# Will this change to a Trainium2 kernel pass its check?

The kernel runs 3 model parts in a row (pythia, phi, minicpm) on the 8 cores of one Trainium2 chip. It is written with Tile and Bass and kept as a source tree under src/, which a build step joins into one file. The check builds it, runs it in the instruction-level simulator with the race detector on, and compares the outputs with a reference. The source before the change passes.

## The change

~~~diff
--- a/src/minicpm/config.py
+++ b/src/minicpm/config.py
@@ -20,7 +20,7 @@
 WQ_CUTS = Cuts(((0, 14), (14, 20)))
 WG_CUTS = Cuts(((0, 5), (5, 10), (10, 15), (15, 20)))
 WD_CUTS = Cuts((t, t + 1) for t in range(6))
-WD_EARLY = 3
+WD_EARLY = 2
 ROW_GC = 0
 ROW_COS = ROW_GC + C
 ROW_SIN = ROW_COS + 32
--- a/src/minicpm/loads.py
+++ b/src/minicpm/loads.py
@@ -39,10 +39,8 @@
     return _cut(k.lat[BL - 1], k.lat[BL - 1][:].rearrange("p t c -> p (t c)"), src, 4)
 def load_absorbed(k, after):
     w_uv = k.ins["w_uv"].rearrange("(p k) h e -> p (k h e)", p=P)
-    w_o = k.ins["w_o"].rearrange("(j q c) n -> q j (c n)", j=4, c=5)
     loads = _last_latents(k)[2:]
     loads += _cut(k.wuv, k.wuv[:].rearrange("p k h e -> p (k h e)"), w_uv, 5)
-    loads += [Load(k.wo, (k.wo[:, j].rearrange("p c n -> p (c n)"), w_o[:, j])) for j in range(4)]
     k.stream.run("absorbed", loads, after, FLIGHT)
 def load_main(k, after):
     gate_up = k.wg.loads(k.ins["w_gate"], k.ins["w_up"])
@@ -52,8 +50,10 @@
 def _down(k, tiles, first):
     src = k.ins["w_down"][0 : KT_F * P, :].rearrange("(p t) n -> p t n", p=P)
     return [Load(tile_, (tile_[:], src[:, t : t + 1])) for t, tile_ in enumerate(tiles, first)]
-def load_down_early(k, after):
-    k.stream.run("w_down_early", _down(k, k.wd_early, KT_F - WD_EARLY), after)
+def load_w_o(k, after):
+    w_o = k.ins["w_o"].rearrange("(j q c) n -> q j (c n)", j=4, c=5)
+    loads = [Load(k.wo, (k.wo[:, j].rearrange("p c n -> p (c n)"), w_o[:, j])) for j in range(4)]
+    k.stream.run("w_o", loads + _down(k, k.wd_early, KT_F - WD_EARLY), after)
 def load_down(k, after):
     k.wd = Sliced(WD_CUTS, [*k.wd_late, *k.wd_early])
     rest = Load(k.wdr, (k.wdr[:], k.ins["w_down"][KT_F * P :, :]))
--- a/src/minicpm/queries.py
+++ b/src/minicpm/queries.py
@@ -35,7 +35,6 @@
     _to_sequences(k, "kv", k.kvrecv, k.kvsend)
 def send_queries(k):
     _to_sequences(k, "queries", k.qrecv, k.qsend)
-    return k.exchange.cc.last_trigger
 def transpose_w_uk(k):
     for c in range(2):
         out = k.ps16[AT.w_uk[c]][0:HE, 0 : HL * P].rearrange("e (h c) -> e h c", c=P)
@@ -63,7 +62,7 @@
         by_hand(k, out, k.qt[64:96, B * h : B * h + B], k.rope[64:96, :], start=h == 0)
     for h, (n, _) in enumerate(where):
         copy(k, "va"[n], dst[:, h, 0:C], groups[h])
-    copy(k, "a", dst[:, :, C:ROW], k.ps[AT.rope][0:B, 0 : HL * ROT].rearrange("b (h r) -> b h r", r=ROT))
+    return copy(k, "a", dst[:, :, C:ROW], k.ps[AT.rope][0:B, 0 : HL * ROT].rearrange("b (h r) -> b h r", r=ROT))
 def receive_queries(k):
     ident = k.ident[0:B, 0:B]
     regions = [k.ps16[b][:, 0 : HL * B] for b in AT.received]
--- a/src/minicpm/weave.py
+++ b/src/minicpm/weave.py
@@ -43,11 +43,11 @@
     rms_to_columns(k)
     queries_to_sbuf(k)
     fill(2)
-    absorb_w_uk(k)
-    k.queries_left = send_queries(k)
+    k.queries_ready = absorb_w_uk(k)
+    send_queries(k)
     fill()
 def keys(k):
-    load_main(k, k.queries_left)
+    load_main(k, k.queries_ready)
     banks(k, 0, 1)
     k.kt = {}
     load_g_m(k)
--- a/src/schedule.py
+++ b/src/schedule.py
@@ -50,7 +50,7 @@
         arrived = phi_weave.out(phi, minicpm)
         fill = phi_down.last_chunk(phi)
         minicpm_weave.head(minicpm, phi, fill)
-        stage("minicpm.query", minicpm_loads.load_down_early, minicpm, arrived)
+        stage("minicpm.query", minicpm_loads.load_w_o, minicpm, arrived)
         phi.stream.flush(late=True)
         minicpm_weave.query(minicpm, fill)
         phi_down.send_rest(phi)
~~~

## Review

The diff moves the four w_o loads from load_absorbed to a new load_w_o, lowers WD_EARLY to 2 and gates load_main on a copy instead of a trigger. Where in src/ are wo, wd_early, wd_late, WD_EARLY, queries_left, last_trigger and load_down_early named?

~~~text
$ grep -rnE '\bwo\b|wd_early|wd_late|WD_EARLY|queries_left|last_trigger|load_down_early|load_absorbed|load_main|load_down\b' src
src/pythia/down.py:15:        filled=[*k.wdown, *k.wo, k.mixT, k.mixR, *k.hid],
src/pythia/plan.py:29:    live("attend", "down", hid=[[P, T]] * JT, wo=[[P, D]] * 3, wdown=[[P, D]] * JT)
src/schedule.py:48:        stage("phi.out", minicpm_loads.load_absorbed, minicpm, settled)
src/schedule.py:53:        stage("minicpm.query", minicpm_loads.load_down_early, minicpm, arrived)
src/common/exchange.py:45:                self.triggers.append(self.cc.last_trigger)
src/common/heads.py:52:    loads = [Load(k.wo[j], (k.wo[j][:], rows(own + j * P, P))) for j in range(2)]
src/common/heads.py:53:    rest = [(k.wo[2][0:REST, :], rows(own + 2 * P, REST))]
src/common/heads.py:55:        rest.append((k.wo[2][REST:P, :], rows((NQ + 2 * P) - own, REST)))
src/common/heads.py:56:    return [*loads, Load(k.wo[2], *rest)]
src/common/heads.py:74:                product(k.rest_of(i), k.wo[2])()
src/common/heads.py:75:    steps = [product(k.mixT[:, j, rows], k.wo[j], start=first and j == 0) for j in range(2)]
src/common/heads.py:78:            steps.append(owned if owns_rest else product(k.rest_of(i), k.wo[2]))
src/phi/down.py:28:    done = [k.hid, k.mixT, k.mixR, *k.wo, *k.wdown[j0:]]
src/phi/down.py:33:    parts, done = [(k.part[1], c) for c in chunks], [k.hid, k.mixT, k.mixR, *k.wo, *k.wdown]
src/phi/weave.py:9:from src.phi.loads import keep_residual, load_down, load_qkv, load_wo
src/phi/weave.py:23:    load_down(k)
src/phi/weave.py:58:    k.pool.memset(k.wo[2][REST:, :], 0.0)
src/phi/plan.py:37:    live("qk", "minicpm.query", wo=[[P, D]] * 3)
src/phi/loads.py:21:def load_down(k):
src/minicpm/mix.py:43:                w = k.wo[:, j, c, NL // 2 * half : NL // 2 * half + NL // 2]
src/minicpm/queries.py:38:    return k.exchange.cc.last_trigger
src/minicpm/config.py:23:WD_EARLY = 3
src/minicpm/weave.py:14:from src.minicpm.loads import load_down, load_down_rest, load_g_m, load_main
src/minicpm/weave.py:47:    k.queries_left = send_queries(k)
src/minicpm/weave.py:50:    load_main(k, k.queries_left)
src/minicpm/weave.py:123:    load_down(k, k.mix_arrived)
src/minicpm/plan.py:5:    B, BL, C, FL, H, HE, HL, HQ, KT_F, KV, NB, REM, ROT, ROW, ROW_END, ST, WD_EARLY, WG_CUTS, WQ_CUTS,
src/minicpm/plan.py:33:    live("phi.out", "mix", wo=[P, 4, 5, NL])
src/minicpm/plan.py:60:    live("mix", "ffn", wdr=[REM, D], wd_late=[[P, 1, D]] * (KT_F - WD_EARLY))
src/minicpm/plan.py:61:    live("query", "ffn", wd_early=[[P, 1, D]] * WD_EARLY)
src/minicpm/ffn.py:6:from src.minicpm.config import B, EPS, KT_F, NB, REM, WD_EARLY
src/minicpm/ffn.py:66:    for n, t in enumerate((*range(KT_F - WD_EARLY, KT_F), *range(KT_F - WD_EARLY))):
src/minicpm/loads.py:5:from src.minicpm.config import BL, C, KT_F, ROW_COS, ROW_GC, ROW_SIN, WD_CUTS, WD_EARLY, WQ_CUTS
src/minicpm/loads.py:40:def load_absorbed(k, after):
src/minicpm/loads.py:45:    loads += [Load(k.wo, (k.wo[:, j].rearrange("p c n -> p (c n)"), w_o[:, j])) for j in range(4)]
src/minicpm/loads.py:47:def load_main(k, after):
src/minicpm/loads.py:55:def load_down_early(k, after):
src/minicpm/loads.py:56:    k.stream.run("w_down_early", _down(k, k.wd_early, KT_F - WD_EARLY), after)
src/minicpm/loads.py:57:def load_down(k, after):
src/minicpm/loads.py:58:    k.wd = Sliced(WD_CUTS, [*k.wd_late, *k.wd_early])
(42 lines in all)
~~~

The list shows live("phi.out", "mix", wo) at src/minicpm/plan.py:33, wd_late at line 60 and wd_early at line 61 sized by WD_EARLY, so one tile moves from the query-to-ffn span to the mix-to-ffn span. What do the other live calls of this plan hold over those spans, and how are their sizes given?

~~~text
$ cat -n src/minicpm/plan.py | sed -n '1,75p'
1	from types import SimpleNamespace
2	from src.common.arena import Lives
3	from src.common.base import D, F32, KD, N_CORES, NL, P
4	from src.minicpm.config import (
5	    B, BL, C, FL, H, HE, HL, HQ, KT_F, KV, NB, REM, ROT, ROW, ROW_END, ST, WD_EARLY, WG_CUTS, WQ_CUTS,
6	)
7	AT = SimpleNamespace(
8	    rows=6, w_uk=(7, 5), turned_x=(3, 4), queries=2, rms=5, new=7, absorbed=(3, 4), rope=5,
9	    rot=((6, 7), (5, 5)), early_keys=(((2, 3), (4, 5)), ((0, 1), (2, 3))), new_rows=(6, 7),
10	    received=(4, 0, 1), scores=((0, 1, 2, 3), (4, 5, 6, 7)), late_keys=((4, 5), (6, 7)), new_columns=7, new_scores=7,
11	    weights=(((0, 1), (2, 3)), ((1, 3), (4, 5), (1, 3))), context=(0, 2), inverse=(2, 6),
12	    mixed=(0, 1, 2), turned_mix=(7, 0, 1, 3, 4), w_o=(2, 6), turned_x2=(3, 4),
13	    gate_up=5, squares=7, turned_hid=(0, 1, 3, 4), shares=(2, 7, 0), out=6,
14	)
15	IDLE = dict(
16	    rope_keys=(0, 1), latents=(0, 1), queries=(4, 2), received=(2, 1), keys_2a=(6, 1), keys_2b=(4, 1),
17	    keys_3a=(6, 1), tail=(3, 1), context=(2, 1), before_fetch=(5, 10), mix=(2, 14), x2=(0, 14), activation=(2, 4),
18	    hid=(2, 1), shares=(0, 6),
19	)
20	def plan():
21	    live = Lives("minicpm")
22	    live.banks(ps=(2, 3, 4, 5, 6, 7, 0, 1))
23	    live("phi.qk", "ffn", x=[B, D])
24	    live("phi.qk", "keys", kvrecv=[B, KV])
25	    live("phi.qk", "attention", qrecv=[B, HL * ROW])
26	    live("phi.qk", "mix", mrecv=[P, 640])
27	    live("phi.qk", "ffn", x2t=[P, KD, B], precv=[P, N_CORES, NB])
28	    live("phi.out", "mix", xs=[B, NL])
29	    live("phi.v", "query", wq=[[P, (b - a) * 480 + 32] for a, b in WQ_CUTS.cuts], gat=[P, 1, KD], wkv=[P, KD, KV])
30	    live("phi.v", "head", wuk=[P, 2, HL * HE], rows=[1, ROW_END])
31	    live("phi.down", "keys", rot=[[P, 32, ROT]] * 2)
32	    live("phi.out", "mix", wuv=[P, 2, H, HE])
33	    live("phi.out", "mix", wo=[P, 4, 5, NL])
34	    live("keys", "ffn", wg=WG_CUTS.tiles(FL, 2))
35	    live("phi.down", "attention", lat=[[P, ST, C]] * BL)
36	    live("phi.down", "query", wukt=[HE, HL, 2, P], rope=[P, ROT], sel4=[B, BL])
37	    live("phi.down", "query", F32, cs=[P, 2], nsin=[P, 1], m7=[B, 2])
38	    live("phi.down", "keys", sel=[B, BL, 64])
39	    live("phi.down", "keys", F32, mask=[B, N_CORES], sm=[B, ROT], cm=[B, KV])
40	    live("phi.down", "attention", idp=[P, 2, H], gcb=[P, C], qe=[P, 2, BL, 64], qr=[P, BL, 64])
41	    live("phi.down", "attention", F32, identf=[P, P])
42	    live("head", "query", xt=[P, KD, B])
43	    live("head", "query", F32, ssum=[B, 1], ra=[B, 1], rab=[B, HQ])
44	    live("query", "query", qt=[HQ, HL * B])
45	    live("query", "keys", qsend=[B, HL * ROW], kvsend=[B, KV])
46	    live("query", "query", F32, rat=[HQ, B])
47	    live("keys", "keys", F32, nrow=[B, KV], nturn=[B, ROT])
48	    live("keys", "keys", dexp=[B, N_CORES, KV], junk=[P, C])
49	    live("keys", "attention", F32, ssq=[P, 2], rst=[P, 2])
50	    live("keys", "attention", nlat=[P, 2, C + ROT], rott=[P, BL * 4, P])
51	    live("keys", "attention", copies=3, kt=[P, ST, P, 2])
52	    live("keys", "ffn", gmt=[P, 1, KD], s4=[P, B])
53	    live("attention", "attention", ncol=[P, 2, 6], pm=[P, 8, P, 2], ptw=[[P, 2, 8, H, 2]] * 2, dg=[[P, 2, H]] * 2)
54	    live("attention", "attention", F32, snew=[P, 2], mx=[[P, 4]] * 2, m4=[[P, 1]] * 2, nb=[[P, 1]] * 2)
55	    live("attention", "attention", F32, sums=[[P, 5]] * 2, total=[[P, 1]] * 2, rs=[[P, 1]] * 2, rsb=[[P, 2, H]] * 2)
56	    live("attention", "mix", ctxt=[P, 2, BL, H])
57	    live("mix", "mix", mixrow=[P, 640], mixt=[P, 5, 4, B], x2s=[B, KD, B])
58	    live("mix", "ffn", part=[P, NL])
59	    live("mix", "ffn", F32, gz=[P, 224])
60	    live("mix", "ffn", wdr=[REM, D], wd_late=[[P, 1, D]] * (KT_F - WD_EARLY))
61	    live("query", "ffn", wd_early=[[P, 1, D]] * WD_EARLY)
62	    live("ffn", "ffn", h2t=[P, KD, B], sq2=[P, KD, B], psend=[P, N_CORES, NB], sqs=[P, B], hid=[P, 224])
63	    live("ffn", "ffn", hidt=[P, KT_F, B], hidr=[REM, B], fin=[P, NB])
64	    live("ffn", "ffn", F32, r2=[P, 1])
65	    return live
~~~

The list shows load_down_early at src/schedule.py:53 inside stage("minicpm.query", ...) and load_absorbed at line 48. How does src/schedule.py order the stages around phi.out and minicpm.query, and what do settled and arrived stand for?

~~~text
$ cat -n src/schedule.py | sed -n '1,75p'
1	from src.common.exchange import block
2	from src.minicpm import loads as minicpm_loads
3	from src.minicpm import queries as minicpm_queries
4	from src.minicpm import weave as minicpm_weave
5	from src.phi import down as phi_down
6	from src.phi import loads as phi_loads
7	from src.phi import norm as phi_norm
8	from src.phi import weave as phi_weave
9	from src.pythia import down as pythia_down
10	from src.pythia import head as pythia_head
11	from src.pythia import loads as pythia_loads
12	from src.pythia import up as pythia_up
13	from src.pythia import weave as pythia_weave
14	STAGES = (
15	    "pythia.head", "pythia.pass_two", "pythia.attend", "pythia.up", "pythia.down", "pythia.sums",
16	    "phi.head", "phi.up", "phi.qk", "phi.v", "phi.down", "phi.out",
17	    "minicpm.head", "minicpm.query", "minicpm.keys", "minicpm.attention", "minicpm.mix", "minicpm.ffn",
18	)
19	def run(arena, pythia, phi, minicpm):
20	    def stage(name, trace, *args):
21	        arena.enter(name)
22	        return trace(*args)
23	    stage("pythia.head", pythia_head.head, pythia)
24	    stage("pythia.pass_two", pythia_weave.pass_two, pythia)
25	    stage("pythia.attend", pythia_weave.attend, pythia)
26	    stage("pythia.up", pythia_up.up, pythia)
27	    stage("pythia.down", pythia_loads.load_residual, pythia)
28	    phi_loads.load_up(phi)
29	    pythia_down.down(pythia)
30	    with block(pythia, pythia_down.traffic(pythia, phi), alternate=True):
31	        stage("pythia.sums", pythia_down.sums, pythia, phi)
32	        phi_norm.gains(phi)
33	        stage("phi.head", phi_weave.head, phi)
34	    handed = len(phi.x)
35	    late = range(handed, len(pythia.recv))
36	    stage("phi.up", phi_weave.up, phi, *(lambda i=i: pythia_down.late_sum(pythia, i) for i in late))
37	    arena.enter("phi.qk")
38	    late = pythia_down.late_traffic(pythia, handed)
39	    with block(phi, phi_down.traffic(phi, minicpm), late, minicpm_queries.traffic(minicpm)):
40	        pythia_down.late_collects(pythia, handed)
41	        phi_weave.qk(phi)
42	        stage("phi.v", minicpm_loads.load_small, minicpm)
43	        minicpm_loads.load_front(minicpm)
44	        phi_weave.v(phi)
45	        stage("phi.down", minicpm_loads.load_cache, minicpm)
46	        phi_weave.down(phi, lambda: minicpm_weave.repeat_angles(minicpm))
47	        settled = phi.exchange.settle()
48	        stage("phi.out", minicpm_loads.load_absorbed, minicpm, settled)
49	        stage("minicpm.head", minicpm_weave.prepare, minicpm)
50	        arrived = phi_weave.out(phi, minicpm)
51	        fill = phi_down.last_chunk(phi)
52	        minicpm_weave.head(minicpm, phi, fill)
53	        stage("minicpm.query", minicpm_loads.load_down_early, minicpm, arrived)
54	        phi.stream.flush(late=True)
55	        minicpm_weave.query(minicpm, fill)
56	        phi_down.send_rest(phi)
57	        stage("minicpm.keys", minicpm_weave.keys, minicpm)
58	        stage("minicpm.attention", minicpm_weave.attention, minicpm)
59	        stage("minicpm.mix", minicpm_weave.mix, minicpm)
60	        phi.exchange.settle()
61	        phi_down.finish_rest(phi)
62	        minicpm_weave.mixed(minicpm)
63	        phi.stream.flush(late=True)
64	        stage("minicpm.ffn", minicpm_weave.ffn, minicpm)
~~~

The plan gives wo a shape and a span from phi.out to mix, and the wd_late tiles a shape and a span from mix to ffn. The schedule enters minicpm.query, issues the early loads after arrived, then calls phi.stream.flush(late=True) before minicpm_weave.query. Where are the stream class, run, flush, Load, FLIGHT and late defined?

~~~text
$ grep -rnE 'class |FLIGHT|stream\b|flush\(|late=|def live|def enter|def settle' src
src/pythia/down.py:32:    k.stream.flush()
src/pythia/plan.py:32:    live("down", "phi.up", recvs_late=[[P, N_CORES, NL]] * 2, xres_late=[[P, NL]] * 2)
src/pythia/loads.py:4:from src.common.stream import Load
src/pythia/loads.py:9:        k.stream.piece(k.x[i][:, a:b], k.ins["x"][i * P : (i + 1) * P, a:b])
src/pythia/loads.py:14:        k.stream.piece(k.angles[j * NT : (j + 1) * NT, :], rows, k.pool)
src/pythia/loads.py:17:    k.stream.run(f"wqkv{first}", loads[first:last])
src/pythia/loads.py:20:    k.stream.run("wup", [bias_load(k), bias, *k.wup.loads(k.ins["w_up"])])
src/pythia/loads.py:23:    k.stream.run("wdown", wo_loads(k) + w_down)
src/pythia/loads.py:27:    mine = bass.ds(k.stream.rank(k.sp) * NL, NL)
src/pythia/loads.py:29:        k.stream.piece(k.xres[i][:], k.ins["x"][i * P : (i + 1) * P, mine])
src/schedule.py:54:        phi.stream.flush(late=True)
src/schedule.py:63:        phi.stream.flush(late=True)
src/common/transpose.py:29:    k.stream.rows(f"{k.name}_{names[0]}", [rows], pieces)
src/common/transpose.py:32:    k.stream.rows(f"{k.name}_{names[0]}", [columns], pieces)
src/common/handover.py:11:    k.stream.store(out_rows(k, i), x[:])
src/common/handover.py:15:    k.stream.store(out_rows(k, i)[:, 0:NL], y[:], late=True)
src/common/handover.py:16:    k.stream.store(out_rows(k, i)[:, NL:], landing[:, NL:], late=True)
src/common/handover.py:21:        k.stream.store_now(engine, k.out[:, columns], landing[:, columns])
src/common/layer.py:5:from src.common.stream import Stream
src/common/layer.py:6:class Program:
src/common/layer.py:12:        self.stream = Stream(tc)
src/common/layer.py:16:        self.stream.flush(late=True)
src/common/layer.py:18:class Layer:
src/common/arena.py:8:class Spec:
src/common/arena.py:14:class Family(list):
src/common/arena.py:18:class Lives:
src/common/arena.py:32:class Block:
src/common/arena.py:86:class Arena:
src/common/arena.py:98:    def enter(self, stage):
src/common/stream.py:3:class Load:
src/common/stream.py:6:class Stream:
src/common/stream.py:17:                hold(self.tc, self.tc.active_crit_inst, after, "stream gate")
src/common/stream.py:27:        self.flush()
src/common/stream.py:28:    def flush(self, late=False, after=None):
src/common/stream.py:46:    def store(self, out, in_, late=False):
src/common/routes.py:4:class Arm:
src/common/weights.py:3:from src.common.stream import Load
src/common/weights.py:4:class Cuts:
src/common/weights.py:13:class Sliced:
src/common/matmul.py:12:class Woven:
(66 lines in all)
~~~

The list points to src/common/stream.py with class Load at line 3, Stream at 6, a hold named "stream gate" at 17 and flush at 28. How does run issue its loads, on which queue, with what gate, and what does it do with three versus four arguments?

~~~text
$ cat -n src/common/stream.py | sed -n '1,65p'
1	from src.common.order import hold
2	RING = 12
3	class Load:
4	    def __init__(self, tiles, *pieces, row=None):
5	        self.tiles, self.pieces, self.row = tiles if isinstance(tiles, list) else [tiles], pieces, row
6	class Stream:
7	    def __init__(self, tc):
8	        self.tc, self.nc, self.turn, self.stores, self.late = tc, tc.nc, 0, [], []
9	        self.sems = [tc.alloc_semaphore(f"bulk{n}") for n in range(RING)]
10	        self.row_sems = [tc.alloc_semaphore(f"rows{n}") for n in range(2)]
11	        self.ranks = {}
12	    def run(self, name, loads, after=None, flight=RING):
13	        sp, done, counts = self.nc.sync, {}, [0] * RING
14	        begun = self.turn
15	        with self.tc.tile_critical(name=name, done=done):
16	            if after is not None:
17	                hold(self.tc, self.tc.active_crit_inst, after, "stream gate")
18	            for load in loads:
19	                n, before = self.turn % RING, (self.turn - flight) % RING
20	                if self.turn - flight >= begun:
21	                    sp.wait_ge(self.sems[before], counts[before])
22	                for out, in_ in load.pieces:
23	                    sp.dma_start(out=out, in_=in_, max_dma_last_dim=load.row).then_inc(self.sems[n], 16)
24	                counts[n] += 16 * len(load.pieces)
25	                done.setdefault((self.sems[n], counts[n]), []).extend(load.tiles)
26	                self.turn += 1
27	        self.flush()
28	    def flush(self, late=False, after=None):
29	        for out, in_ in [*self.stores, *(self.late if late else [])]:
30	            store = self.store_now(self.nc.sync, out, in_)
31	            if after is not None:
32	                hold(self.tc, store.ins, after, "store gate")
33	        self.stores, self.late = [], [] if late else self.late
34	    def piece(self, out, in_, engine=None):
35	        return (engine or self.nc.sync).dma_start(out=out, in_=in_)
36	    def rows(self, name, tiles, pieces):
37	        sem = self.row_sems[0]
38	        self.row_sems.reverse()
39	        with self.tc.tile_critical(name=name, done={(sem, 16 * len(pieces)): tiles}):
40	            for out, in_ in pieces:
41	                self.nc.scalar.dma_start(out=out, in_=in_).then_inc(sem, 16)
42	    def rank(self, engine):
43	        if id(engine) not in self.ranks:
44	            self.ranks[id(engine)] = engine.partition_id()
45	        return self.ranks[id(engine)]
46	    def store(self, out, in_, late=False):
47	        (self.late if late else self.stores).append((out, in_))
48	    def store_now(self, engine, out, in_):
49	        return engine.dma_start(out=out, in_=in_, cond=self.rank(engine) == 0)
~~~

The list points to src/common/handover.py, where lines 15 and 16 store with late=True; src/schedule.py:54 flushes late stores after the early loads. Which tiles do those late stores and the code around line 11 read, and what else does this file hand over?

~~~text
$ cat -n src/common/handover.py | sed -n '1,30p'
1	from src.common.base import BF16, D, N_CORES, NL, P
2	def landings(k, tiles):
3	    k.landing = {i: k.nc.dram_tensor(f"{k.name}_landing{i}", [P, D], BF16)[:, :] for i in tiles}
4	    return [*k.landing.values()]
5	def out_rows(k, i):
6	    return k.out[i * P : (i + 1) * P, :]
7	def hand_over(k, slot, x, y):
8	    k.exchange.send(slot, (x[:].rearrange("p (r f) -> p r f", r=N_CORES), y), repeat="R p f -> S p R f")
9	    return k.exchange.arrive(slot, x)
10	def store_x(k, i, x):
11	    k.stream.store(out_rows(k, i), x[:])
12	def collect(k, i):
13	    landing, y = k.landing[i], k.y[i]
14	    k.exchange.to_root(f"out{i}", landing, lambda rank: [(landing[:, rank * NL : (rank + 1) * NL], y[:])])
15	    k.stream.store(out_rows(k, i)[:, 0:NL], y[:], late=True)
16	    k.stream.store(out_rows(k, i)[:, NL:], landing[:, NL:], late=True)
17	def deliver(k, slot, landing, pieces):
18	    k.exchange.to_root_at_once(slot, landing, pieces)
19	    for half, engine in enumerate((k.sp, k.act)):
20	        columns = slice(D // 2 * half, D // 2 * (half + 1))
21	        k.stream.store_now(engine, k.out[:, columns], landing[:, columns])
~~~

The list points to src/common/arena.py: Spec at line 8, Lives at 18, Block at 32, Arena at 86 and enter at 98. How are tiles placed, when are bytes of a live span freed, and what order does a new tile wait on?

~~~text
$ cat -n src/common/arena.py | sed -n '1,80p'
1	from bisect import insort
2	from math import prod
3	from random import Random
4	from src.common.base import BANK_BYTES, BF16, F32, PSUM
5	ALIGN = 32
6	SMALL, MOVES = 640, 6000
7	SIZE = {BF16: 2, F32: 4}
8	class Spec:
9	    def __init__(self, name, shape, dtype, born, dies, copies):
10	        self.name, self.shape, self.dtype = name.replace(".", "_"), shape, dtype
11	        self.born, self.dies, self.copies, self.taken = born, dies, copies, 0
12	        self.stride = -(-prod(shape[1:]) * SIZE[dtype] // ALIGN) * ALIGN
13	        self.bytes = self.family = self.stride * copies
14	class Family(list):
15	    def __init__(self, shapes, wrap=list):
16	        super().__init__(shapes)
17	        self.wrap = wrap
18	class Lives:
19	    def __init__(self, layer):
20	        self.layer, self.tiles, self.turns = layer, {}, {}
21	    def banks(self, **turns):
22	        self.turns |= {f"{self.layer}.{name}": list(turn) for name, turn in turns.items()}
23	    def __call__(self, born, dies, dtype=BF16, copies=1, **shapes):
24	        born, dies = (s if "." in s else f"{self.layer}.{s}" for s in (born, dies))
25	        for name, shape in shapes.items():
26	            name, alone = f"{self.layer}.{name}", not isinstance(shape[0], list)
27	            family = [shape] if alone else shape
28	            specs = [Spec(f"{name}_{i}", form, dtype, born, dies, copies) for i, form in enumerate(family)]
29	            for spec in specs:
30	                spec.family = sum(s.bytes for s in specs)
31	            self.tiles[name] = specs, (lambda tiles: tiles[0]) if alone else getattr(shape, "wrap", list)
32	class Block:
33	    def __init__(self, specs):
34	        self.specs, self.first, self.last = specs, specs[0].first, specs[0].last
35	        self.bytes = sum(s.bytes for s in specs)
36	    def place(self, at):
37	        for s in self.specs:
38	            s.at = at
39	            at += s.bytes
40	def pack(specs, stages, limit):
41	    when = {stage: n for n, stage in enumerate(stages)}
42	    small, blocks = {}, []
43	    for s in specs:
44	        s.first, s.last = when[s.born], when[s.dies]
45	        assert s.first <= s.last, s.name
46	        if s.bytes <= SMALL:
47	            small.setdefault((s.first, s.last), []).append(s)
48	        else:
49	            blocks.append(Block([s]))
50	    blocks += map(Block, small.values())
51	    life = lambda b: b.last - b.first + 1
52	    orders = (
53	        lambda b: -b.bytes, lambda b: -b.bytes * life(b), lambda b: (-life(b), -b.bytes), lambda b: (b.first, -b.bytes),
54	        lambda b: (-b.last, -b.bytes), lambda b: (b.first, b.last, -b.bytes),
55	    )
56	    dice = Random(1)
57	    starts = (sorted(blocks, key=key) for key in orders)
58	    height, at, order = min(((*first_fit(queue), queue) for queue in starts), key=lambda plan: plan[0])
59	    for _ in range(MOVES):
60	        if height <= limit:
61	            break
62	        queue = list(order)
63	        high = [n for n, b in enumerate(queue) if at[b] + b.bytes > height - 2048]
64	        n = dice.choice(high) if dice.random() < 0.5 else dice.randrange(len(queue))
65	        block = queue.pop(n)
66	        queue.insert(dice.randrange(n) if n and dice.random() < 0.7 else dice.randrange(len(queue) + 1), block)
67	        lower, places = first_fit(queue)
68	        if lower <= height:
69	            height, at, order = lower, places, queue
70	    for block, start in at.items():
71	        block.place(start)
72	    return height
73	def first_fit(blocks):
74	    placed, at, height = [], {}, 0
75	    for new in blocks:
76	        lowest = 0
77	        for start, end, s in placed:
78	            if s.first <= new.last and new.first <= s.last:
79	                if lowest + new.bytes <= start:
80	                    break
~~~

arena.py:40-72 packs blocks by their bytes and life spans. Hazards: bytes of wd_late's fourth tile; ring semaphores reused across runs, with counts restarting at zero (stream.py:13); load_main's weaker gate; SP blocked ahead of the stores at schedule.py:54. arena.enter at line 98 stayed unread. What do hold, copy, after-values and FLIGHT look like?

~~~text
$ grep -rnE 'hold\(|def copy|return .*(copy|activation|\.ins\b)|FLIGHT|\.ins\b|settled|mix_arrived|return arrived|def arrive|def out\(' src
src/pythia/norm.py:47:def copy_norm(k, tiles, t0, t1, ps, engine):
src/pythia/loads.py:9:        k.stream.piece(k.x[i][:, a:b], k.ins["x"][i * P : (i + 1) * P, a:b])
src/pythia/loads.py:13:        rows = k.ins[name][:, :].rearrange("(i p) e -> i (p e)", i=NT)
src/pythia/loads.py:16:    loads = k.wqkv.loads(*(k.ins[name] for name in ("w_q", "w_k", "w_v")))
src/pythia/loads.py:19:    bias = Load(k.bup16, (k.bup16[:], k.ins["b_up"][:].rearrange("(f p) -> f p", p=P)))
src/pythia/loads.py:20:    k.stream.run("wup", [bias_load(k), bias, *k.wup.loads(k.ins["w_up"])])
src/pythia/loads.py:22:    w_down = [Load(k.wdown[f], (k.wdown[f][:], k.ins["w_down"][f * P : (f + 1) * P, :])) for f in range(JT)]
src/pythia/loads.py:29:        k.stream.piece(k.xres[i][:], k.ins["x"][i * P : (i + 1) * P, mine])
src/schedule.py:47:        settled = phi.exchange.settle()
src/schedule.py:48:        stage("phi.out", minicpm_loads.load_absorbed, minicpm, settled)
src/common/partials.py:9:    return copy(k, engine, part[:, :, c * CW : (c + 1) * CW], ps[:])
src/common/transpose.py:3:def copy(k, engine, out, src):
src/common/transpose.py:4:    return {"v": k.dve.tensor_copy, "a": k.act.copy, "g": k.pool.tensor_copy}[engine](out=out, in_=src)
src/common/transpose.py:7:        return k.act.activation(out=out, in_=src, func=ACT.Identity, scale=scale, bias=bias)
src/common/transpose.py:28:    pieces = [(place, as_row(k.ins[name])) for place, name in zip(places, names)]
src/common/transpose.py:31:    pieces = [(columns[:, j], k.ins[name][:].rearrange("(p t) -> p t", t=KD)) for j, name in enumerate(names)]
src/common/layer.py:22:        self.ins = {key[len(name) + 1 :]: ap for key, ap in ins.items() if key.startswith(name + "_")}
src/common/stream.py:17:                hold(self.tc, self.tc.active_crit_inst, after, "stream gate")
src/common/stream.py:32:                hold(self.tc, store.ins, after, "store gate")
src/common/order.py:4:def hold(tc, inst, after, reason):
src/common/order.py:5:    tc.add_manual_dep(inst, after.ins.name, _dep(mybir.DependencyClass.Sync), reason=reason)
src/common/order.py:8:        tc.declare_no_dep(later.ins, one.ins, reason=reason)
src/common/exchange.py:47:    def arrive(self, slot, *buffers):
src/common/softmax.py:4:    return k.act.activation(out=out, in_=scores, func=ACT.Exp, scale=scale, bias=bias, **more)
src/common/heads.py:23:    rows = (as_row(k.ins[name]).to_broadcast([P, NL]) for name in BIASES)
src/common/heads.py:47:    return k.act.activation(out=out, in_=src, func=ACT.Gelu_apprx_tanh, bias=bias, scale=1.0)
src/common/heads.py:49:    w_o, shared = k.ins["w_o"], k.ins["w_o"].shape[0] > NQ
src/common/norms.py:9:        return k.act.activation(out=out, in_=out, func=ACT.Exp, scale=-0.5)
src/phi/weave.py:104:def out(k, following):
src/phi/loads.py:8:    k.stream.run("phi_up", [*k.wup.loads(k.ins["w_up"]), bias_load(k)])
src/phi/loads.py:11:    angles = lambda name: k.ins[name][:, :].rearrange("(t p) c -> p t c", t=NT)
src/phi/loads.py:12:    loads = k.wqk.loads(k.ins["w_q"], k.ins["w_k"])
src/phi/loads.py:15:        (k.bup[:], k.ins["b_up"][:].rearrange("(m j) -> m j", j=JT)),
src/phi/loads.py:17:    k.stream.run("phi_qkv", loads + k.wv.loads(k.ins["w_v"]))
src/phi/loads.py:19:    src = k.ins["w_down"][:, :].rearrange("(m j) n -> m j n", m=P)
src/minicpm/weave.py:119:    k.mix_arrived = send_mix(k)
src/minicpm/weave.py:123:    load_down(k, k.mix_arrived)
src/minicpm/loads.py:6:GATE_ROWS, FLIGHT = (2000, None, 4000, 2000), 4
src/minicpm/loads.py:11:        (rows[:, ROW_COS : ROW_COS + 16], k.ins["cos"][:, :]), (rows[:, ROW_SIN : ROW_SIN + 16], k.ins["sin"][:, :]),
src/minicpm/loads.py:12:        (rows[:, ROW_GC : ROW_GC + C], as_row(k.ins["g_c"])),
(53 lines in all)
~~~

Answered: hold takes after.ins (src/common/order.py:5), copy returns its instruction on k.act for "a" (transpose.py:3-4), FLIGHT is 4. Still open: counts restart at zero per run on twelve shared semaphores. How does lib's tile_critical treat done, earlier users of a semaphore, and consumers that wait much later?

~~~text
$ grep -rnE 'def tile_critical|done\b.*(sem|dict|wait)|sem_clear|clear_sem|active_crit_inst|crit.*sem|sem.*crit' lib/concourse
(library or docs, not printed)
~~~

The grep pointed to lib/concourse/tile_rust.pyi, tile_critical at line 849 with done at 854. For w_o and wd_early in one section and later runs on the same twelve semaphores: what does done promise, does each consumer wait separately, and when may a semaphore be used again?

~~~text
$ cat -n lib/concourse/tile_rust.pyi | sed -n '846,915p'
(library or docs, not printed)
~~~

The stub gives the signature of tile_critical without its rule for done, so semaphore reuse stays open. The counts of stream.py:13 are zero at each run, and the new run has 4 + WD_EARLY = 6 loads. What do the pages in docs/ say of done, clearing, waits of readers and reuse between sections?

~~~text
$ grep -rnE 'tile_critical|`done`|done=|critical section|critical.*semaphore|semaphore.*critical' docs
(library or docs, not printed)
~~~

The grep pointed to docs/trainium-docs/programming-models/02-tile.md, lines 118-160: sections may share a semaphore because values count from entry. The w_o loads may still be in flight when a later run takes their semaphores, since stream.py:20 skips waits on loads of earlier runs. Do these lines make later sections wait for earlier increments?

~~~text
$ cat -n docs/trainium-docs/programming-models/02-tile.md | sed -n '135,166p'
(library or docs, not printed)
~~~

Answered: 02-tile.md:151-157 says body instructions wait for earlier work on their tensors, readers wait for the listed value, a listed semaphore is counted across sections, and this core's increments of it wait for the previous section's count. That closes semaphore reuse, given the page. Left open: arena.py from line 81, loads.py's unprinted lines, phi/weave.py:104 and the exchange. Does the check agree that the change passes?

## Verdict

1. The change moves four w_o loads from the section after settled (schedule.py:48) to the one gated on arrived (line 53), makes WD_EARLY 2, and gates load_main on a copy instead of the exchange's last trigger.
2. Memory: plan.py:33 keeps wo live from phi.out to mix, so the later write falls inside its span. One wd tile moves from line 61 (query to ffn) to line 60 (mix to ffn); the total from mix on is equal, and the stages from query to attention hold less. The packer is a search (arena.py:56-69), so its result is likely, not proved, to fit.
3. Reads of wo: mix.py:43 reads it. stream.py:25 lists wo under four counts, and the Tile page makes a reader wait for all of them.
4. Semaphores, the heaviest risk: the new run has 4 + 2 = 6 loads, below RING 12, so stream.py:20 adds no wait. The page says that Tile counts a listed semaphore across sections and that this core's increments of it wait for the previous section's count. Closed.
5. Gate: transpose.py:4 returns an instruction, which order.py:5 accepts. The earlier start of load_main drops only that gate; body instructions still wait for earlier work on their tensors. qsend lives through keys (plan.py:45), so wg (line 34) cannot share its bytes.
6. SP order: the new section keeps its place and its arrived gate ahead of the late stores. What arrived needs was not read; a cycle remains open but unlikely.
7. The wd order in ffn.py:66 follows WD_EARLY; unprinted lines of loads.py remain open. Likely passes.

Forecast: passes.

## The check

~~~text
tile_stack_pythia_phi_minicpm_b.py: 49 modules, 2405 lines
Relative error of output 0 in the simulator: 3.986e-03
Relative error of output 1 in the simulator: 5.796e-03
Relative error of output 2 in the simulator: 7.377e-03
1 passed
~~~

## What the pass rests on

The check answered that the change passes. The arrival counts of the moved w_o loads are the candidate: wo is listed under four of them. In the changed file, how is each Load listed, what do load_main and load_down run, and which loads take the semaphores after w_o?

~~~text
$ cat -n src/minicpm/loads.py | sed -n '30,70p'
30	    ]
31	    w_uk = Load(k.wuk, (k.wuk[:], k.ins["w_uk"].rearrange("(p k) h e -> p k (h e)", p=P)))
32	    w_kv = Load(k.wkv, (k.wkv[:], model_slices(k.ins["w_kv"], 0, 20)))
33	    k.stream.run("front", [w_q[0], w_uk, w_kv, *w_q[1:]])
34	def load_cache(k):
35	    loads = [_rot(k, 0), _latents(k, 0), _latents(k, 1), _rot(k, 1), _latents(k, 2)]
36	    k.stream.run("cache", loads + _last_latents(k)[:2])
37	def _last_latents(k):
38	    src = k.ins["lat_past"].rearrange("b (p t) c -> b p (t c)", p=P)[BL - 1]
39	    return _cut(k.lat[BL - 1], k.lat[BL - 1][:].rearrange("p t c -> p (t c)"), src, 4)
40	def load_absorbed(k, after):
41	    w_uv = k.ins["w_uv"].rearrange("(p k) h e -> p (k h e)", p=P)
42	    loads = _last_latents(k)[2:]
43	    loads += _cut(k.wuv, k.wuv[:].rearrange("p k h e -> p (k h e)"), w_uv, 5)
44	    k.stream.run("absorbed", loads, after, FLIGHT)
45	def load_main(k, after):
46	    gate_up = k.wg.loads(k.ins["w_gate"], k.ins["w_up"])
47	    for load, row in zip(gate_up, GATE_ROWS):
48	        load.row = row
49	    k.stream.run("main", gate_up, after)
50	def _down(k, tiles, first):
51	    src = k.ins["w_down"][0 : KT_F * P, :].rearrange("(p t) n -> p t n", p=P)
52	    return [Load(tile_, (tile_[:], src[:, t : t + 1])) for t, tile_ in enumerate(tiles, first)]
53	def load_w_o(k, after):
54	    w_o = k.ins["w_o"].rearrange("(j q c) n -> q j (c n)", j=4, c=5)
55	    loads = [Load(k.wo, (k.wo[:, j].rearrange("p c n -> p (c n)"), w_o[:, j])) for j in range(4)]
56	    k.stream.run("w_o", loads + _down(k, k.wd_early, KT_F - WD_EARLY), after)
57	def load_down(k, after):
58	    k.wd = Sliced(WD_CUTS, [*k.wd_late, *k.wd_early])
59	    rest = Load(k.wdr, (k.wdr[:], k.ins["w_down"][KT_F * P :, :]))
60	    k.stream.run("w_down", [rest, *_down(k, k.wd_late[:1], 0)], after)
61	def load_down_rest(k, after):
62	    k.stream.run("w_down_rest", _down(k, k.wd_late[1:], 1), after)
~~~

Each of the four loads at line 55 lists wo. GATE_ROWS holds entries for four loads of main (line 47); w_down has two loads and w_down_rest three. src/minicpm/mix.py:43 reads wo. On which engine does it read all four j parts, and does another wait stand before that read?

~~~text
$ cat -n src/minicpm/mix.py | sed -n '1,65p'
1	from src.common.base import F32, N_CORES, NL, P
2	from src.common.matmul import by_hand
3	from src.common.transpose import copy
4	from src.minicpm.config import B, HE, HL
5	from src.minicpm.plan import AT
6	def apply_w_uv(k):
7	    ctx = k.ctxt[:].rearrange("p c i m -> p c (i m)")
8	    first, second, third = (k.ps[b] for b in AT.mixed)
9	    for bank, odd, heads in ((first, 0, range(HL)), (second, 1, range(3)), (third, 1, range(3, HL))):
10	        for c in range(2):
11	            for h in heads:
12	                for j in range(4):
13	                    r = 2 * j + odd
14	                    m, col = N_CORES * h + r, HE * (h - heads[0])
15	                    out = bank[32 * j : 32 * j + 25, col : col + HE]
16	                    w = k.wuv[:, c, HL * r + h, :]
17	                    by_hand(k, out, ctx[:, c, m : m + 121 : 5], w, start=h == heads[0] and c == 0)
18	    copy(k, "a", k.mixrow[:, 0:NL], first[:, 0:NL])
19	    copy(k, "a", k.mixrow[:, NL + 3 * HE :], third[:, 0 : 2 * HE])
20	    copy(k, "v", k.mixrow[:, NL : NL + 3 * HE], second[:, 0 : 3 * HE])
21	def _gather_rows(k, slot, out, in_):
22	    k.exchange.send(slot, (out, in_), tracked=True, repeat="R p f -> S (R p) f")
23	    return k.exchange.arrive(slot, out)
24	def send_mix(k):
25	    return _gather_rows(k, "mix", k.mrecv[:], k.mixrow[0::8, :])
26	def send_x2(k):
27	    flat = lambda t: t.rearrange("p t b -> p (t b)")
28	    return _gather_rows(k, "x2", flat(k.x2t[:]), flat(k.x2s[0::2]))
29	def transpose_mix(k):
30	    dst = k.mixt[:].bitcast(F32).rearrange("p c j (r i) -> p c j r i", r=N_CORES)
31	    for c, bank in enumerate(AT.turned_mix):
32	        k.pe.transpose(k.ps16[bank][:, 0:P], k.mrecv[:, c::5], k.ident[:])
33	        src = k.ps[bank][:, 0:64].rearrange("p (r j i) -> p j r i", r=N_CORES, j=4)
34	        copy(k, "av"[c % 2], dst[:, c], src)
35	def open_w_o(k):
36	    for half, bank in enumerate(AT.w_o):
37	        x = k.xs[:, NL // 2 * half : NL // 2 * half + NL // 2]
38	        by_hand(k, k.ps[bank][0:B, 0 : NL // 2], k.ident[0:B, 0:B], x, start=True)
39	def apply_w_o(k):
40	    for c in range(5):
41	        for half, bank in enumerate(AT.w_o):
42	            for j in range(4):
43	                w = k.wo[:, j, c, NL // 2 * half : NL // 2 * half + NL // 2]
44	                out = k.ps[bank][32 * j : 32 * j + 32, 0 : NL // 2]
45	                by_hand(k, out, k.mixt[:, c, j, :], w, start=c == 0 and j > 0)
46	    for half, bank in enumerate(AT.w_o):
47	        cols = slice(NL // 2 * half, NL // 2 * half + NL // 2)
48	        copy(k, "va"[half], k.part[:, cols], k.ps[bank][:, 0 : NL // 2])
49	def transpose_x2(k):
50	    banks = [k.ps[b] for b in AT.turned_x2]
51	    out = [banks[h][64 * h : 64 * h + B, 0 : 10 * B].rearrange("p (t b) -> p t b", b=B) for h in range(2)]
52	    for n in range(10):
53	        for h in range(2):
54	            t = 2 * n + h
55	            cols = k.part[:, t::10] if t < 10 else k.part[:, t : t + 10 * (B - 1) + 1 - 10 : 10]
56	            by_hand(k, out[h][0 : cols.shape[1], n, :], cols, k.s4[:], start=n == 0)
57	    copy(k, "v", k.x2s[0:31, 0:10], out[0][0:31])
58	    copy(k, "a", k.x2s[0:31, 10:20], out[1][0:31])
~~~

The Tile page said at lines 147-157 that a reader waits for all the values a tile is listed under. Its list of what the kernel itself must do starts at line 166. Does that list leave an unlisted arrival to the kernel, so that a missing value would race, and is an empty list under a value accepted?

~~~text
$ cat -n docs/trainium-docs/programming-models/02-tile.md | sed -n '166,185p'
(library or docs, not printed)
~~~

mix.py:39-45 reads every j part of wo through by_hand, whose engine was not printed; those lines show no wait before it. The page leaves true values to the kernel (line 168) and line 149 of it splits the work of ordering between Tile and the kernel under `done=`. With wo listed only under the first load's value, does anything else order the reads behind loads 1 to 3?

In load_w_o each of the four loads lists wo under its own semaphore, so stream.py:25 makes wo finished when all four counts are reached, and apply_w_o waits for all of them. The patch lists wo under load j = 0 alone. The writes of j = 1, 2 and 3 then finish under counts that no reader of wo waits for. The matmuls of mix.py:43-45 should be unordered with those DMA writes, and the race detector should report a data race on wo; the values themselves may still arrive in time.

~~~diff
--- a/src/minicpm/loads.py
+++ b/src/minicpm/loads.py
@@ -52,7 +52,7 @@
     return [Load(tile_, (tile_[:], src[:, t : t + 1])) for t, tile_ in enumerate(tiles, first)]
 def load_w_o(k, after):
     w_o = k.ins["w_o"].rearrange("(j q c) n -> q j (c n)", j=4, c=5)
-    loads = [Load(k.wo, (k.wo[:, j].rearrange("p c n -> p (c n)"), w_o[:, j])) for j in range(4)]
+    loads = [Load([] if j else k.wo, (k.wo[:, j].rearrange("p c n -> p (c n)"), w_o[:, j])) for j in range(4)]
     k.stream.run("w_o", loads + _down(k, k.wd_early, KT_F - WD_EARLY), after)
 def load_down(k, after):
     k.wd = Sliced(WD_CUTS, [*k.wd_late, *k.wd_early])
~~~

Data race: the simulator's race detector raises RaceCondition between a w_o DMA write into minicpm wo, j = 1, 2 or 3, and a read of wo in apply_w_o (src/minicpm/mix.py:43-45).

~~~text
tile_stack_pythia_phi_minicpm_b.py: 49 modules, 2405 lines
E   concourse.bass_interp.WorkerRaceCondition: Worker process crashed during simulation: 1 (exit code 1), 2 (exit code 1), 3 (exit code 1), 4 (exit code 1), 5 (exit code 1), 7 (exit code 1), 8 (exit code 1)
E   Worker 1 raised bass_rust.RaceCondition: Single-core race (core 0)
E   READ(minicpm_wo_0_7407) without proper synchronization with prior op WRITE(minicpm_wo_0_7407) that updates bulk5 to 160, but this READ only waited on bulk5 >= 144. The prior op is SDMA packets on HWDGE queue of SP (qSPDynamicHW) engines 0,1,2,3,4,5,6,7,8,9,10,11,12,13,14,15 (#135 on engine 0).
E   Prior Instruction I-7590 :  SP DMACopy wait:S[bulk5]>=144 out=[dt.bfloat16@minicpm_wo_0_7407_set+1600:[[6400, 128], [1, 1600]]] in=[dt.bfloat16@minicpm_w_o_set+204800:[[1600, 128], [1, 1600]]] queue=qSPDynamicHW mode=Copy oob_is_err=True cce_op=AluOpType.bypass single_packet=False ant_dge_precooked=True  update:S[bulk5]+=16 layer=timed_kernel
E   Current Instruction I-8745 :  PE Matmult out=[dt.float32@minicpm_ps_b2_7431_set+16384:[[512, 32], [1, 160]]] in=[dt.bfloat16@minicpm_wo_0_7407_set+1600:[[6400, 128], [1, 160]], dt.bfloat16@minicpm_mixt_0_8472_set+32:[[640, 128], [1, 32]]] start_tensor_calc=True stop_tensor_calc=True tile_size=(128, 32) tile_position=(0, 32) ldweights=False  layer=timed_kernel
E   Prior WRITE AP: PhysicalAccessPattern(ap=[[6400, 128], [1, 1600]], offset=1600, dtype=dt.bfloat16, dynamic_ap_info=None, memref='minicpm_wo_0_7407', memsetref='minicpm_wo_0_7407_set', shape_register=None, bass_ap=None)
E   Current READ AP: PhysicalAccessPattern(ap=[[6400, 128], [1, 160]], offset=1600, dtype=dt.bfloat16, dynamic_ap_info=None, memref='minicpm_wo_0_7407', memsetref='minicpm_wo_0_7407_set', shape_register=None, bass_ap=None)
E   Shadow view of prior WRITE:2510
E   Shadow view of current READ:3694
E   Prior Instruction Traceback:
E     File "test_sim_stack_pythia_phi_minicpm_b.py", line 1161, in test_tile_stack_pythia_phi_minicpm_b
E       _rtest()
E     File "test_sim_stack_pythia_phi_minicpm_b.py", line 867, in test_tile_stack_pythia_phi_minicpm_b
E       _ret = tile_stack_pythia_phi_minicpm_b_kernel(tc, ins, outs)
E     File "src/main.py:18, in tile_stack_pythia_phi_minicpm_b_kernel
E       schedule__run(program.arena, *(common_layer__Layer(program, name, ins, out) for (name, _, _), out in zip(LAYERS, outs)))
E     File "src/schedule.py:53, in schedule__run
E       stage("minicpm.query", minicpm_loads__load_w_o, minicpm, arrived)
E     File "src/schedule.py:22, in stage
E       return trace(*args)
E     File "src/minicpm/loads.py:56, in minicpm_loads__load_w_o
E       k.stream.run("w_o", loads + minicpm_loads___down(k, k.wd_early, minicpm_config__KT_F - minicpm_config__WD_EARLY), after)
E     File "src/common/stream.py:23, in run
E       sp.dma_start(out=out, in_=in_, max_dma_last_dim=load.row).then_inc(self.sems[n], 16)
E   Current Instruction Traceback:
E     File "test_sim_stack_pythia_phi_minicpm_b.py", line 1161, in test_tile_stack_pythia_phi_minicpm_b
E       _rtest()
E     File "test_sim_stack_pythia_phi_minicpm_b.py", line 867, in test_tile_stack_pythia_phi_minicpm_b
E       _ret = tile_stack_pythia_phi_minicpm_b_kernel(tc, ins, outs)
E     File "src/main.py:18, in tile_stack_pythia_phi_minicpm_b_kernel
E       schedule__run(program.arena, *(common_layer__Layer(program, name, ins, out) for (name, _, _), out in zip(LAYERS, outs)))
E     File "src/schedule.py:62, in schedule__run
E       minicpm_weave__mixed(minicpm)
E     File "src/minicpm/weave.py:127, in minicpm_weave__mixed
E       minicpm_mix__apply_w_o(k)
E     File "src/minicpm/mix.py:45, in minicpm_mix__apply_w_o
E       common_matmul__by_hand(k, out, k.mixt[:, c, j, :], w, start=c == 0 and j > 0)
E     File "src/common/matmul.py:3, in common_matmul__by_hand
E       return k.pe.matmul(out, lhsT=lhsT, rhs=rhs, start=start, stop=stop, skip_group_check=True)
E   caused by RuntimeError: in instruction I-8745: OpDebugInfo(OpDebugInfoData { op_name: None, tensorizer_id: None, filename: Some("tile_stack_pythia_phi_minicpm_b.py"), lineno: Some(494), bass_funcname: Some("common_matmul__by_hand"), kernel_name: Some("test_tile_stack_pythia_phi_minicpm_b:timed_kernel"), 
E   (The other workers' errors are in this exception's `raised`, and on stderr.)
1 failed
~~~

## Why

The w_o loads moved from load_absorbed to load_w_o, and each of the four still lists k.wo, so src/common/stream.py:25 records wo under the counts of all four. The matmuls at src/minicpm/mix.py:45 read wo, and the changed kernel passed. With wo listed under the first load alone, worker 1 raised RaceCondition: a PE Matmult read wo at offset 1600, written by an SP DMACopy that updates bulk5 to 160, while the read had waited only on bulk5 >= 144. This bears out the listing; the runs do not isolate the later placement, WD_EARLY at 2, the copy as gate of load_main, or the order on SP. In these runs, the reads of wo held with wo listed under all four of its loads, and raced when it was listed under only the first.

Read before the verdict: src/minicpm/plan.py:1-75, src/schedule.py:1-75, src/common/stream.py:1-65, src/common/handover.py:1-30, src/common/arena.py:1-80, lib/concourse/tile_rust.pyi:846-915, docs/trainium-docs/programming-models/02-tile.md:135-166.
